# Will this change to a Trainium2 kernel pass its check?

The kernel runs 3 model parts in a row (qwen306, citri, f5) on the 8 cores of one Trainium2 chip. It is written with Tile and Bass and kept as a source tree under src/, which a build step joins into one file. The check builds it, runs it in the instruction-level simulator with the race detector on, and compares the outputs with a reference. The source before the change passes.

## The change

~~~diff
--- a/src/citri/output.py
+++ b/src/citri/output.py
@@ -1,13 +1,12 @@
 from src.citri import plan
 from src.citri.config import D, KD, OWN, T
-from src.common import exchange, turn
+from src.common import turn
 from src.common.base import BF16, P
 def run(ctx):
-    nc, y1 = ctx.nc, ctx.kept["y1T"]
-    whole = ctx.kept["y1_whole"] = nc.dram_tensor("y1_whole", [T, D], BF16)
+    y1 = ctx.kept["y1T"]
     t = ctx.bank("y1_turned", [OWN, KD, P], BF16, 2)
     turn.blocks(ctx, t, [y1[:, k, :] for k in range(KD)])
     mine = ctx.sb("y1_rows", [OWN, KD, P], BF16, plan.NAT)
     turn.evacuate(ctx, False, mine, t)
-    exchange.to_first(ctx, whole[:, :], [(0, OWN, mine.rearrange("t k d -> t (k d)"))])
+    ctx.kept["to_first"].send(ctx.outs[1], [T, D], [(0, OWN, mine.rearrange("t k d -> t (k d)"))])
 
--- a/src/common/exchange.py
+++ b/src/common/exchange.py
@@ -1,5 +1,5 @@
 from concourse.replica_groups import get_cc_xor_peer_info
-from src.common.base import CORES, ENG
+from src.common.base import BF16, CORES, ENG
 ALL = [list(range(CORES))]
 def _send(ctx, recv, send, **pattern):
     with ctx.tc.collective(replica_groups=ALL, shared_outs=[recv], sems=1) as cc:
@@ -10,28 +10,53 @@
     _send(ctx, recv, send, rearrange=pattern)
 def gather(ctx, recv, send, pattern="R p f -> S p R f"):
     _send(ctx, recv, send, repeat=pattern)
-def to_first(ctx, whole, parts):
-    tc = ctx.tc
-    for first, rows, tile in parts:
-        ctx.nc.gpsimd.dma_start(out=whole[first : first + rows, :], in_=tile)
-    with tc.collective(replica_groups=ALL, shared_outs=[whole], sems=1, stream="out") as cc:
-        (sem,) = cc.sems
-        for arm in tc.SwitchCoreId([ENG.Pool]):
+class ToFirst:
+    def __init__(self, ctx):
+        self.ctx, self.total, self.pairs = ctx, {}, []
+        self.sems = [ctx.tc.alloc_semaphore(f"rows_arrived{i}", fresh=True) for i in range(2)]
+        self.count, self.flag = 0, ctx.tc.alloc_semaphore("rows_flag")
+    def peer(self, arm, rank):
+        return get_cc_xor_peer_info(arm.logical - arm.logical % CORES + rank, rank, node_id_4=arm.node_id_4)
+    def send(self, out, shape, parts):
+        nc, name = self.ctx.nc, f"rows{self.count}"
+        self.count += 1
+        whole, own = (nc.dram_tensor(f"{name}_{n}", shape, BF16) for n in ("whole", "own"))
+        self.pairs.append((out, whole, own, [(first, rows) for first, rows, _ in parts]))
+        for first, rows, tile in parts:
+            nc.sync.dma_start(out=own[first : first + rows, :], in_=tile)
+        for arm in self.ctx.tc.SwitchCoreId([ENG.Pool]):
             rank = arm.logical % CORES
-            to_0 = lambda r: get_cc_xor_peer_info(arm.logical - rank + r, r, node_id_4=arm.node_id_4)
             if rank == 0:
-                cc.wait_entry_barrier(synchronizes=[whole])
-                total = sum(to_0(r).peer_dma_mask.bit_count() for r in range(1, CORES))
-                cc.wait_inc(sem, total * len(parts), acquire=[whole])
+                masks = [self.peer(arm, r).peer_dma_mask for r in range(1, CORES)]
+                self.total[int(arm)] = self.total.get(int(arm), 0) + sum(m.bit_count() for m in masks) * len(parts)
                 continue
-            peer = to_0(rank)
+            peer = self.peer(arm, rank)
             for first, rows, tile in parts:
-                out = whole[first + rows * rank : first + rows * (rank + 1), :]
-                where = dict(pid=peer.peer_pid, routing_id=peer.peer_routing_id, dma_engine_mask=peer.peer_dma_mask)
-                cc.remote_dma(out, tile, remote_sem=sem, **where)
-def store(ctx, pairs):
-    for arm in ctx.tc.SwitchCoreId([ENG.SP]):
-        if arm.logical % CORES == 0:
-            for out, whole in pairs:
-                ctx.nc.sync.dma_start(out=out[:, :], in_=whole[:, :])
+                nc.gpsimd.remote_dma(
+                    whole[first + rows * rank : first + rows * (rank + 1), :],
+                    tile,
+                    remote_sem=self.sems[0],
+                    local_sem=None,
+                    pid=peer.peer_pid,
+                    routing_id=peer.peer_routing_id,
+                    dma_engine_mask=peer.peer_dma_mask,
+                )
+    def store(self):
+        tc, nc, whole = self.ctx.tc, self.ctx.nc, [pair[1] for pair in self.pairs]
+        with tc.tile_critical(name=f"rows_arrived{self.count}", done={(self.flag, 1): [w[:, :] for w in whole]}):
+            nc.sync.clobber_nop([nc.sync.lower_ap(w[:, :]) for w in whole])
+            for arm in nc.sync.switch_core_id():
+                if arm.logical % CORES == 0:
+                    nc.sync.wait_ge(self.sems[0], self.total[int(arm)])
+            nc.sync.nop().then_inc(self.flag, 1)
+        for arm in tc.SwitchCoreId([ENG.SP]):
+            if arm.logical % CORES:
+                continue
+            for out, whole, own, parts in self.pairs:
+                for first, rows in parts:
+                    nc.sync.dma_start(out=out[first : first + rows, :], in_=own[first : first + rows, :])
+                    rest = slice(first + rows, first + CORES * rows)
+                    nc.sync.dma_start(out=out[rest, :], in_=whole[rest, :])
+        self.pairs, self.total = [], {}
+        self.sems.pop(0)
 
--- a/src/f5/ffn.py
+++ b/src/f5/ffn.py
@@ -1,4 +1,4 @@
-from src.common import exchange, pipeline, turn
+from src.common import pipeline, turn
 from src.common.base import ACT, ALU, BF16, F32, P
 from src.common.stream import column_blocks, row_blocks
 from src.f5 import plan
@@ -36,12 +36,10 @@
                 self.ctx.stream.done(f"{name}{j}")
         return gated(self.ctx, "f5_y2", self.out, self.ctx.kept["mod"][5], start, BF16, plan.Y2)
 def output(ctx, y2):
-    nc = ctx.nc
-    whole = nc.dram_tensor("y2_whole", [T, D], BF16)
     t = ctx.bank("y2_turned", [OWN, KD, P], BF16, 1)
     turn.blocks(ctx, t, [y2[:, k, :] for k in range(KD)])
     mine = ctx.sb("y2_rows", [OWN, KD, P], BF16, plan.NAT)
-    nc.vector.tensor_copy(mine, t)
-    exchange.to_first(ctx, whole[:, :], [(0, OWN, mine.rearrange("t k d -> t (k d)"))])
-    exchange.store(ctx, [(ctx.outs[2], whole)])
+    ctx.nc.vector.tensor_copy(mine, t)
+    ctx.kept["to_first"].send(ctx.outs[2], [T, D], [(0, OWN, mine.rearrange("t k d -> t (k d)"))])
+    ctx.kept["to_first"].store()
 
--- a/src/qwen/output.py
+++ b/src/qwen/output.py
@@ -1,16 +1,14 @@
-from src.common import exchange, turn
+from src.common import turn
 from src.common.base import BF16, P
 from src.qwen import plan
 from src.qwen.config import CITRI, D, FRONT, HALO, KD, SPLIT, T
 def run(ctx):
-    nc, y0 = ctx.nc, ctx.kept["y0T"]
-    whole = ctx.kept["y0_whole"] = nc.dram_tensor("y0_whole", [T, D], BF16)
-    parts = []
+    y0, parts = ctx.kept["y0T"], []
     for b, (name, col, n, at, row) in enumerate((("front", 0, FRONT, plan.Y0F, 0), ("citri", FRONT + HALO, CITRI, plan.Y0C, SPLIT))):
         t = ctx.bank(f"y0_{name}_turned", [n, KD, P], BF16, 2 + b)
         turn.blocks(ctx, t, [y0[:, k, col : col + n] for k in range(KD)])
         mine = ctx.sb(f"y0_{name}", [n, KD, P], BF16, at)
         turn.evacuate(ctx, b == 0, mine, t)
         parts.append((row, n, mine.rearrange("t k d -> t (k d)")))
-    exchange.to_first(ctx, whole[:, :], parts)
+    ctx.kept["to_first"].send(ctx.outs[0], [T, D], parts)
 
--- a/src/schedule.py
+++ b/src/schedule.py
@@ -24,6 +24,7 @@
     arena.close()
 def start(ctx):
     kept = ctx.kept
+    kept["to_first"] = exchange.ToFirst(ctx)
     load.start(ctx)
     consts.build(ctx)
     act.use(ctx, act.EXP)
@@ -66,6 +67,6 @@
     send = f5_attention.Attention(ctx).run()
     recv = ctx.sb("f5_mix_recv", [P, 8, 64], BF16, fplan.MIXR)
     exchange.scatter(ctx, recv, send.rearrange("p (s t) -> p s t", s=8))
-    exchange.store(ctx, [(ctx.outs[0], kept["y0_whole"]), (ctx.outs[1], kept["y1_whole"])])
+    kept["to_first"].store()
     f5_ffn.output(ctx, f5_ffn.Ffn(ctx, *f5_oproj.run(ctx, recv, base)).run())
 
~~~

## Review

The change replaces a collective with an entry barrier by bare remote DMAs on two fresh semaphores, and moves the final copies of each store behind one wait. This look asks where src uses remote_dma, to_first, alloc_semaphore, tile_critical, collective and wait_ge.

~~~text
$ grep -rnE 'remote_dma|to_first|alloc_semaphore|tile_critical|collective\(|wait_ge|SwitchCoreId|switch_core_id|clobber_nop|exchange\.|barrier|NAT\b|Y0F|Y0C' src
src/citri/squeeze.py:19:    exchange.gather(ctx, every, mine, "R p f -> S (R p) f")
src/citri/output.py:10:    mine = ctx.sb("y1_rows", [OWN, KD, P], BF16, plan.NAT)
src/citri/output.py:12:    exchange.to_first(ctx, whole[:, :], [(0, OWN, mine.rearrange("t k d -> t (k d)"))])
src/citri/plan.py:16:NAT = SMALL + 512
src/qwen/output.py:9:    for b, (name, col, n, at, row) in enumerate((("front", 0, FRONT, plan.Y0F, 0), ("citri", FRONT + HALO, CITRI, plan.Y0C, SPLIT))):
src/qwen/output.py:15:    exchange.to_first(ctx, whole[:, :], parts)
src/qwen/plan.py:28:Y0F = GATE
src/qwen/plan.py:29:Y0C = GATE + 2048
src/qwen/attention.py:66:            exchange.scatter(self.ctx, self.recv[h], send)
src/schedule.py:68:    exchange.scatter(ctx, recv, send.rearrange("p (s t) -> p s t", s=8))
src/schedule.py:69:    exchange.store(ctx, [(ctx.outs[0], kept["y0_whole"]), (ctx.outs[1], kept["y1_whole"])])
src/common/exchange.py:5:    with ctx.tc.collective(replica_groups=ALL, shared_outs=[recv], sems=1) as cc:
src/common/exchange.py:7:        inc = cc.remote_dma_broadcast_einops(recv, send, remote_sem=sem, **pattern)
src/common/exchange.py:13:def to_first(ctx, whole, parts):
src/common/exchange.py:17:    with tc.collective(replica_groups=ALL, shared_outs=[whole], sems=1, stream="out") as cc:
src/common/exchange.py:19:        for arm in tc.SwitchCoreId([ENG.Pool]):
src/common/exchange.py:23:                cc.wait_entry_barrier(synchronizes=[whole])
src/common/exchange.py:31:                cc.remote_dma(out, tile, remote_sem=sem, **where)
src/common/exchange.py:33:    for arm in ctx.tc.SwitchCoreId([ENG.SP]):
src/f5/plan.py:30:NAT = T1 + 2048
src/f5/plan.py:31:RSTD = NAT + 2048
src/f5/mod.py:37:    exchange.gather(ctx, every, mine)
src/f5/enter.py:19:    exchange.gather(ctx, every, n, "R p k t -> S p k (R t)")
src/f5/enter.py:21:    exchange.gather(ctx, y1, ctx.kept["y1T"], "R p k t -> S p k (R t)")
src/f5/ffn.py:43:    mine = ctx.sb("y2_rows", [OWN, KD, P], BF16, plan.NAT)
src/f5/ffn.py:45:    exchange.to_first(ctx, whole[:, :], [(0, OWN, mine.rearrange("t k d -> t (k d)"))])
src/f5/ffn.py:46:    exchange.store(ctx, [(ctx.outs[2], whole)])
~~~

The list shows that exchange.store is called from schedule.py line 69 and ffn.py line 46, and that src before the change holds no tile_critical, no clobber_nop and no alloc_semaphore. Hazards opened: reuse of a sent tile under local_sem=None, a lost entry barrier, stale semaphore counts, a blocked SP queue, and key mismatch in total. Where do the libraries define fresh semaphores, critical sections and the remote send?

~~~text
$ grep -rnE 'def alloc_semaphore|def tile_critical|def remote_dma|def clobber_nop|def switch_core_id|class SwitchCoreId|def SwitchCoreId|fresh|local_sem|done=|def wait_entry_barrier' lib/concourse
(library or docs, not printed)
~~~

The list from src named the calls of the old code only. Beside the look in the libraries, this one asks what the pages in docs say about remote DMA, local_sem, fresh semaphores, critical sections and entry barriers, and in which files.

~~~text
$ grep -rnE 'local_sem|fresh|tile_critical|remote_dma|clobber_nop|entry.barrier' docs
(library or docs, not printed)
~~~

The library look pointed to tile_rust.pyi lines 734 to 748 for fresh semaphores and line 849 for critical sections, the docs look to 02-tile.md lines 86 to 180 and collectives.md line 380. This read asks what a critical section with done= waits for and which instructions it holds back.

~~~text
$ cat -n docs/trainium-docs/programming-models/02-tile.md | sed -n '114,184p'
(library or docs, not printed)
~~~

The library look listed 232 lines and cut at 40, so the definition of the single remote send did not show. This look asks where remote_dma, TileCollectiveContext and their rules on local_sem stand in the Tile stub and in bass.py.

~~~text
$ grep -rnE 'remote_dma\(|def remote_dma|local_sem=None|local_sem is None|without (a )?`*local_sem|class .*Collective' lib/concourse
(library or docs, not printed)
~~~

The library look pointed to tile_rust.pyi line 734 for alloc_semaphore and line 849 for tile_critical. This read asks what fresh=True promises.

~~~text
$ cat -n lib/concourse/tile_rust.pyi | sed -n '732,811p'
(library or docs, not printed)
~~~

The docs lines showed that values under done= count from the section's entry, and that Tile adds the count at entry of a listed semaphore to the body's own wait_ge (02-tile.md lines 147 and 157); by the stub, fresh=True takes an id never cleared while the context was open. The grep pointed to bass_core_rust.pyi line 242 for the send. What does it say of local_sem=None and of a needed handshake?

~~~text
$ cat -n lib/concourse/bass_core_rust.pyi | sed -n '225,300p'
(library or docs, not printed)
~~~

The same grep pointed to tile.py line 1108 for the send inside a collective, which the old code used, and line 603 for the class. This read asks what local semaphore that send passes and what else it adds, such as an entry barrier.

~~~text
$ cat -n lib/concourse/tile.py | sed -n '1085,1142p'
(library or docs, not printed)
~~~

The first grep put both stores at schedule.py line 69 and ffn.py line 46. This read asks in what traced order the stages, weight loads, sends and stores stand, and whether an order is forced on the SP or Pool queue.

~~~text
$ cat -n src/schedule.py | sed -n '1,75p'
1	from src.citri import blocks, taps
2	from src.citri import ffn as citri_ffn
3	from src.citri import output as y1_output
4	from src.common import act, consts, exchange
5	from src.common.arena import RING_SLOTS, Arena
6	from src.common.base import P, BF16, Ctx
7	from src.common.pipeline import merge, spread
8	from src.common.stream import Stream
9	from src.f5 import attention as f5_attention
10	from src.f5 import enter, mod, prepare
11	from src.f5 import ffn as f5_ffn
12	from src.f5 import oproj as f5_oproj
13	from src.f5 import plan as fplan
14	from src.qwen import attention, load, mlp, oproj, output, qkv
15	def run(tc, ins, outs):
16	    arena = Arena(tc)
17	    ctx = Ctx(tc, ins, outs, arena)
18	    ctx.stream = Stream(ctx)
19	    with tc.manual_schedule():
20	        start(ctx)
21	        qwen(ctx)
22	        citri(ctx)
23	        f5(ctx)
24	    arena.close()
25	def start(ctx):
26	    kept = ctx.kept
27	    load.start(ctx)
28	    consts.build(ctx)
29	    act.use(ctx, act.EXP)
30	    ctx.stream.add(mod.loads(ctx) + oproj.loads(ctx) + mlp.loads(ctx))
31	    ctx.stream.add(citri_ffn.loads(ctx, 0) + prepare.loads(ctx) + citri_ffn.loads(ctx, 1))
32	    ctx.stream.add(f5_oproj.loads(ctx) + f5_ffn.loads(ctx))
33	    for b in range(2):
34	        taps.load(ctx, b)
35	    mod.load(ctx)
36	    ctx.stream.start(8)
37	    kept["vec"].turn(7)
38	    load.gain_rows(ctx)
39	    load.tables(ctx, ctx.nc.gpsimd, slice(4, 8))
40	    consts.flags(ctx)
41	def qwen(ctx):
42	    heads = qkv.Qkv(ctx)
43	    vectors = [lambda: taps.vectors(ctx, 0), lambda: taps.vectors(ctx, 1), lambda: mod.vectors(ctx), lambda: mod.condition(ctx)]
44	    heads.run(spread(vectors, 7))
45	    qkv.keep_own(ctx)
46	    ctx.stream.start(RING_SLOTS)
47	    build = taps.matrices(ctx, 0) + taps.matrices(ctx, 1)
48	    mixes = attention.Attention(ctx).run(merge({3: [lambda: mod.run(ctx)]}, spread(build, 0, each=5)))
49	    prepare.load(ctx)
50	    oproj.run(ctx, mixes)
51	    mlp.Mlp(ctx).run({8: [lambda: prepare.widen(ctx)], 10: [lambda: mod.columns(ctx)]}, {0: [lambda: prepare.tables(ctx)]})
52	def citri(ctx):
53	    def first_wait():
54	        output.run(ctx)
55	        taps.biases(ctx, 1)
56	        prepare.weights(ctx)
57	        taps.gains(ctx, 1)
58	    blocks.first(ctx, ctx.kept["y0T"][:, :6, 48:], first_wait)
59	    blocks.second(ctx, lambda: prepare.up_bias(ctx))
60	def f5(ctx):
61	    kept = ctx.kept
62	    enter.run(ctx)
63	    y1_output.run(ctx)
64	    enter.residual(ctx)
65	    base = f5_oproj.gate_base(ctx, "f5_x1", kept["mod"][2], kept["f5_xr"], kept["f5"]["b_o"])
66	    send = f5_attention.Attention(ctx).run()
67	    recv = ctx.sb("f5_mix_recv", [P, 8, 64], BF16, fplan.MIXR)
68	    exchange.scatter(ctx, recv, send.rearrange("p (s t) -> p s t", s=8))
69	    exchange.store(ctx, [(ctx.outs[0], kept["y0_whole"]), (ctx.outs[1], kept["y1_whole"])])
70	    f5_ffn.output(ctx, f5_ffn.Ffn(ctx, *f5_oproj.run(ctx, recv, base)).run())
~~~

The stub gave only signatures, tile.py passes the same absent local semaphore but adds an order token and, for the collective's first operation in a basic block, an entry-barrier wait, both of which the change drops, and schedule.py lines 19 to 23 force traced order. Does tile_rust.pyi say whether a clobber_nop counts as an access, and whether a send without barrier is refused?

~~~text
$ grep -rnE 'clobber_nop|[Cc]lobberNop|entry barrier.*(raise|refus|race|must)|(must|raise|refus|without).*(entry barrier|handshake)|outside .?tc\.collective|remote_sem_alloc_barrier' lib/concourse/tile_rust.pyi
(nothing)
~~~

The earlier grep pointed to tile.py line 603 for the collective class, whose text line 1122 cites for the semaphore that releases the sent tile. This read asks which rules it states for completion of a send, for the entry barrier and for sends outside a collective.

~~~text
$ cat -n lib/concourse/tile.py | sed -n '603,682p'
(library or docs, not printed)
~~~

The schedule read put the y0 send in first_wait, the y1 send after enter.run and the first store after the scatter of line 68. This look asks how ctx.sb places tiles, which offsets NAT, Y0F and Y0C hold, and what stands on the SP and Pool queues.

~~~text
$ grep -rnE 'def sb|alloc_sbuf|sbuf_pool|alloc_tile_pool|def tile\(|def place|(nc|self\.nc)\.(sync|gpsimd)\.|free_semaphores|^(SMALL|GATE|T1|NAT|Y0F|Y0C) =' src
src/citri/plan.py:15:SMALL = X1 + 2016
src/citri/plan.py:16:NAT = SMALL + 512
src/citri/taps.py:10:    nc.sync.dma_start(out=w_sq, in_=ins[f"citri_w_sq{b}"][:, :].rearrange("(k p) n -> p k n", p=P))
src/citri/taps.py:12:    nc.sync.dma_start(out=w_ex[:SQ, :], in_=ins[f"citri_w_ex{b}"][:, :])
src/citri/taps.py:13:    nc.sync.dma_start(out=w_ex[SQ:, :], in_=ins[f"citri_b_ex{b}"][:].unsqueeze(0))
src/citri/taps.py:15:    nc.sync.dma_start(out=b_sq, in_=ins[f"citri_b_sq{b}"][:].unsqueeze(1))
src/qwen/plan.py:14:SMALL = TEMP + TEMP_BUFS * TEMP_BUF
src/qwen/plan.py:25:GATE = RSTD + 544 + 32
src/qwen/plan.py:28:Y0F = GATE
src/qwen/plan.py:29:Y0C = GATE + 2048
src/qwen/attention.py:14:            ctx.nc.gpsimd.memset(send[:, 0, FRONT:FIRST], 0.0)
src/qwen/attention.py:15:            ctx.nc.gpsimd.memset(send[:, 7, END:], 0.0)
src/qwen/load.py:7:    ctx.nc.sync.dma_start(out=tile, in_=ctx.ins["qwen306_x"][P * i : P * i + P, :])
src/qwen/load.py:23:        nc.sync.dma_start(out=raw[:, i], in_=ins[f"qwen306_{name}"][:, :].rearrange("(i p) d -> p i d", p=P))
src/qwen/load.py:25:        nc.sync.dma_start(out=gains[:, i, :], in_=ins[f"qwen306_g_{name}"][:].partition_broadcast(P))
src/qwen/qkv.py:10:        nc.gpsimd.memset(self.xT[:, :, T:], 0.0)
src/qwen/qkv.py:76:        self.ctx.nc.gpsimd.tensor_scalar(s[:, :, :, 0], self.small[:, :, 8:10], SCALE, None, ALU.mult)
src/qwen/qkv.py:77:        self.ctx.nc.gpsimd.tensor_scalar(s[:, :, :, 1], self.small[:, :, 8:10], -SCALE, None, ALU.mult)
src/common/base.py:11:    def sb(self, name, shape, dtype, at):
src/common/arena.py:19:        self.sbuf = self.stack.enter_context(tc.sbuf_pool(name="arena", bufs=1))
src/common/arena.py:28:    def sb(self, name, shape, dtype, at):
src/common/stream.py:15:                self.ctx.nc.sync.dma_start(out=tile if cols is None else tile[:, :, cols], in_=src)
src/common/consts.py:6:    nc.gpsimd.memset(ones, 1.0)
src/common/consts.py:8:    nc.gpsimd.affine_select(ident, ones, [[-1, P]], ALU.is_equal, 0.0, base=0, channel_multiplier=1)
src/common/consts.py:10:    nc.gpsimd.memset(causal, 0.0)
src/common/consts.py:11:    nc.gpsimd.affine_select(causal, causal, [[-1, P]], ALU.is_ge, MASKED, base=0, channel_multiplier=1)
src/common/consts.py:14:        nc.gpsimd.memset(ctx.kept[name], value)
src/common/consts.py:18:    ctx.kept["pid"] = nc.gpsimd.partition_id()
src/common/consts.py:20:    nc.gpsimd.memset(table, 1.0)
src/common/consts.py:21:    nc.gpsimd.memset(table[:, 0:1], 0.0)
src/common/consts.py:22:    nc.gpsimd.memset(table[:, 15:16], 0.0)
src/common/consts.py:25:        nc.gpsimd.tensor_copy(ctx.kept[name], table[:, ds(ctx.kept["pid"] + 8 * i, 1)])
src/common/vectors.py:16:            ctx.nc.sync.dma_start(out=self.rows[first : first + count, :], in_=src)
src/common/exchange.py:16:        ctx.nc.gpsimd.dma_start(out=whole[first : first + rows, :], in_=tile)
src/common/exchange.py:36:                ctx.nc.sync.dma_start(out=out[:, :], in_=whole[:, :])
src/common/norms.py:10:    ctx.nc.gpsimd.tensor_tensor(out, in_, ctx.kept["minus_half"].to_broadcast(list(out.shape)), ALU.pow)
src/build.py:181:    def place(name):
src/f5/plan.py:19:SMALL = XR + 1024
src/f5/plan.py:29:T1 = Y2 + 1024
src/f5/plan.py:30:NAT = T1 + 2048
(45 lines in all)
~~~

The class text in tile.py lines 632 to 636 answered that a send without local_sem gets a DMA-complete semaphore from Tile; whether a bare send differs did not show. The pattern on clobber_nop found nothing in tile_rust.pyi, so its weight in the race detector stays open. The last grep showed a pool named arena, and NAT as SMALL + 512 in citri and T1 + 2048 in f5, without the final numbers. Does the changed kernel pass the check?

## Verdict

1. The change replaces the collective of exchange.py line 17, with its entry barrier and wait_inc, by bare remote sends. Core 0 now waits on SP inside a section, and its own rows go through a second DRAM tensor.
2. Counts: y0 and y1 increment sems[0], and the one wait takes the sum of their mask bits times their parts. store() pops that semaphore, so y2 increments the other. rows_flag gains 1 per section, counted from entry (02-tile.md line 147). Closed.
3. Blocking: schedule.py line 19 forces traced order. The sends of y0 and y1 (lines 54 and 63) precede the store of line 69, so no peer's send needs work that core 0 has behind its SP wait. The y2 store follows its send likewise. Closed.
4. Reads of whole: done= lists whole, so the output DMAs wait for the flag, which SP increments after wait_ge. Rows of rank 0 come from own, and rest skips them. Closed.
5. Reuse of the sent tile: tile.py lines 632 to 636 give a send without local_sem a semaphore of Tile. That this holds for a bare send is likely; the arena code was not read. Open, small.
6. Lost barrier: whole is a new tensor and fresh=True avoids ids cleared while the context was open (tile_rust.pyi lines 742 to 746). Whether the build demands a barrier is open.
7. The weightiest risk is clobber_nop standing before the wait: if the detector counts it as a write, peers' sends race. 02-tile.md line 170 offers it to name a write that no operand shows; that it is harmless here is likely. Open.

Forecast: passes.

## The check

~~~text
tile_stack_qwen306_citri_f5.py: 37 modules, 1319 lines
Relative error of output 0 in the simulator: 2.938e-03
Relative error of output 1 in the simulator: 3.540e-03
Relative error of output 2 in the simulator: 4.477e-03
1 passed
~~~

## What the pass rests on

The check passed with relative errors from 2.938e-03 to 4.477e-03, so the changed kernel passes; the run does not show why, nor did it settle what clobber_nop counts as in the race detector. This trial asks what the run reports when SP of core 0 no longer waits for the peers' rows.

The wait_ge of core 0 on sems[0] in ToFirst.store guards the rows that seven peers write into the whole tensors. In the section, done= lists whole at rows_flag 1, and SP raises that flag itself. With a nop in its place the flag comes up without any arrival, so the output DMAs of core 0 read rows that nothing orders behind the peers' sends. The kernel should build and fail in the simulator, with a race on a whole tensor.

~~~diff
--- a/src/common/exchange.py
+++ b/src/common/exchange.py
@@ -47,7 +47,7 @@
             nc.sync.clobber_nop([nc.sync.lower_ap(w[:, :]) for w in whole])
             for arm in nc.sync.switch_core_id():
                 if arm.logical % CORES == 0:
-                    nc.sync.wait_ge(self.sems[0], self.total[int(arm)])
+                    nc.sync.nop()
             nc.sync.nop().then_inc(self.flag, 1)
         for arm in tc.SwitchCoreId([ENG.SP]):
             if arm.logical % CORES:
~~~

Data race: the build should succeed, and the race detector should report a RaceCondition on core 0 between an SP output DMA that reads a whole tensor, likely rows1_whole at the first store, and a peer's remote write.

~~~text
tile_stack_qwen306_citri_f5.py: 37 modules, 1319 lines
E   concourse.bass_interp.WorkerRaceCondition: Worker process crashed during simulation: 1 (exit code 1)
E   Worker 1 raised bass_rust.RaceCondition: Multi-core race on rows0_whole: prior op issued by core 1, current op issued by core 0 (detected on core 0)
E   READ(rows0_whole) without proper synchronization with prior op WRITE(rows0_whole) that updates rows_arrived0 to 16, but this READ only waited on rows_arrived0 >= 0. The current op is SDMA packets on HWDGE queue of SP (qSPDynamicHW) engines 0,1,2,3,4,5,6,7,8,9,10,11,12,13,14,15 (#97 on engine 0).
E   Prior Instruction I-2734 :  PL RemoteDMAHostgenTriggerAnt wait:S[Activation_88]>=119 out=[dt.bfloat16@rows0_whole_set+49152:[[1, 1], [1, 49152]]] in=[dt.bfloat16@y0_front_2710_set:[[1024, 48], [1, 1024]]] local_sem_update=SyncUpdate(sync_type='semaphore', id=124, ant_name='DMAHOSTGEN0_88', update_mode='sem-add-imm', update_value=16, update_reg=None) dma_engine_masks=[65535] alu_ops=[0] n_srcs=[1] n_dsts=[1] dst_core_ids=[4] dst_routing_ids=[0] dst_write_sems=[101] dst_write_sem_names=['rows_arrived0'] src_core_ids=[256] src_read_sems=[256] src_read_sem_names=['']  layer=timed_kernel
E   Current Instruction I-5482 :  SP DMACopy wait:S[rows_flag]>=1 out=[dt.bfloat16@out_0_set+49152:[[21504, 16], [1, 21504]]] in=[dt.bfloat16@rows0_whole_set+49152:[[21504, 16], [1, 21504]]] queue=qSPDynamicHW mode=Copy oob_is_err=True cce_op=AluOpType.bypass single_packet=False ant_dge_precooked=False  update:S[DMAHW4_88]+=16 layer=timed_kernel
E   Prior WRITE AP: PhysicalAccessPattern(ap=[[1, 1], [1, 49152]], offset=49152, dtype=dt.bfloat16, dynamic_ap_info=None, memref='rows0_whole', memsetref='rows0_whole_set', shape_register=None, bass_ap=None)
E   Current READ AP: PhysicalAccessPattern(ap=[[21504, 16], [1, 21504]], offset=49152, dtype=dt.bfloat16, dynamic_ap_info=None, memref='rows0_whole', memsetref='rows0_whole_set', shape_register=None, bass_ap=None)
E   Shadow view of prior WRITE:1882
E   Shadow view of current READ:2099
E   Prior Instruction Traceback:
E     File "test_sim_stack_qwen306_citri_f5.py", line 1161, in test_tile_stack_qwen306_citri_f5
E       _rtest()
E     File "test_sim_stack_qwen306_citri_f5.py", line 867, in test_tile_stack_qwen306_citri_f5
E       _ret = tile_stack_qwen306_citri_f5_kernel(tc, ins, outs)
E     File "src/main.py:8, in tile_stack_qwen306_citri_f5_kernel
E       schedule__run(tc, ins, outs)
E     File "src/schedule.py:22, in schedule__run
E       schedule__citri(ctx)
E     File "src/schedule.py:59, in schedule__citri
E       citri_blocks__first(ctx, ctx.kept["y0T"][:, :6, 48:], first_wait)
E     File "src/citri/blocks.py:36, in citri_blocks__first
E       meanwhile()
E     File "src/schedule.py:55, in first_wait
E       qwen_output__run(ctx)
E     File "src/qwen/output.py:13, in qwen_output__run
E       ctx.kept["to_first"].send(ctx.outs[0], [qwen_config__T, qwen_config__D], parts)
E     File "src/common/exchange.py:35, in send
E       nc.gpsimd.remote_dma(
E   Current Instruction Traceback:
E     File "test_sim_stack_qwen306_citri_f5.py", line 1161, in test_tile_stack_qwen306_citri_f5
E       _rtest()
E     File "test_sim_stack_qwen306_citri_f5.py", line 867, in test_tile_stack_qwen306_citri_f5
E       _ret = tile_stack_qwen306_citri_f5_kernel(tc, ins, outs)
E     File "src/main.py:8, in tile_stack_qwen306_citri_f5_kernel
E       schedule__run(tc, ins, outs)
E     File "src/schedule.py:23, in schedule__run
E       schedule__f5(ctx)
E     File "src/schedule.py:70, in schedule__f5
E       kept["to_first"].store()
E     File "src/common/exchange.py:59, in store
E       nc.sync.dma_start(out=out[rest, :], in_=whole[rest, :])
E   caused by RuntimeError: in instruction I-5482: OpDebugInfo(OpDebugInfoData { op_name: None, tensorizer_id: None, filename: Some("tile_stack_qwen306_citri_f5.py"), lineno: Some(296), bass_funcname: Some("common_exchange__ToFirst.store"), kernel_name: Some("test_tile_stack_qwen306_citri_f5:timed_kernel"), 
1 failed
~~~

## Why

In src/common/exchange.py, ToFirst.store makes SP on core 0 wait with wait_ge on sems[0] for the summed increments of the peers' sends before it raises rows_flag, under which done= lists the whole tensors. With a nop in place of that wait, the run ended in a RaceCondition on core 0: the SP DMA from rows0_whole to the output waited for rows_flag >= 1, but of rows_arrived0 only for >= 0, against core 1's remote write. The runs do not isolate the second semaphore, the clobber_nop or the dropped entry barrier. To carry away: in these runs, core 0's copies from the whole tensors to the outputs held with a wait for the peers' summed increments ahead of them, and failed once that wait was removed.

Read before the verdict: docs/trainium-docs/programming-models/02-tile.md:114-184, lib/concourse/tile_rust.pyi:732-811, lib/concourse/bass_core_rust.pyi:225-300, lib/concourse/tile.py:1085-1142, src/schedule.py:1-75, lib/concourse/tile.py:603-682.
